# Will this change to a Trainium2 kernel pass its check?

The kernel runs 3 model parts in a row (fnetl, yuan, dsdec) on the 8 cores of one Trainium2 chip. It is written with Tile and Bass and kept as a source tree under src/, which a build step joins into one file. The check builds it, runs it in the instruction-level simulator with the race detector on, and compares the outputs with a reference. The source before the change passes.

## The change

~~~diff
--- a/src/common/exchange.py
+++ b/src/common/exchange.py
@@ -29,30 +29,35 @@
             yield
             assert not self.sems, f"{len(self.sems)} sends are missing"
             self.opened = None
-    def send(self, *parts):
+    def send(self, *parts, also=()):
         if not self.opened:
             with self.over(*(part.dst for part in parts)):
-                self._send(parts)
+                self._send(parts, also)
         else:
-            self._send(parts)
+            self._send(parts, also)
         self.tc.no_sync_barrier()
-    def _send(self, parts):
-        cc, waits = self.opened, []
-        for part in parts:
-            arrived = self.sems.pop(0)
-            if part.slot:
-                self._to_root(cc, arrived, part)
-            else:
-                waits.append((part, arrived, cc.remote_dma_broadcast_einops(part.dst, part.src, remote_sem=arrived, **part.form)))
-        for part, arrived, step in waits:
-            cc.wait_inc(arrived, step, acquire=[part.dst])
-    def _to_root(self, cc, arrived, part):
+    def _send(self, parts, also):
+        cc, parts = self.opened, [(part, self.sems.pop(0)) for part in parts]
+        rooted = [(part, arrived) for part, arrived in parts if part.slot]
+        steps = [
+            (part, arrived, cc.remote_dma_broadcast_einops(part.dst, part.src, remote_sem=arrived, **part.form))
+            for part, arrived in parts
+            if not part.slot
+        ]
+        for part, arrived, step in steps:
+            cc.wait_inc(arrived, step, acquire=[part.dst, *also], block_collective=bool(rooted))
+            also = ()
+        if rooted:
+            self._to_root(cc, rooted)
+    def _to_root(self, cc, parts):
         for arm in self.tc.SwitchCoreId([mybir.EngineType.Pool], n=ARMS):
             rank, root = place_of(arm)
             engines = get_dma_mask_from_physical(int(arm), root.phys)
-            cc.remote_dma(part.slot(rank), part.src, remote_sem=arrived, pid=root.pnc, routing_id=root.rid, dma_engine_mask=engines)
+            for part, arrived in parts:
+                cc.remote_dma(part.slot(rank), part.src, remote_sem=arrived, pid=root.pnc, routing_id=root.rid, dma_engine_mask=engines)
             if rank == 0:
-                cc.wait_inc(arrived, sum(masks_to_root(arm)), acquire=[part.dst])
+                for part, arrived in parts:
+                    cc.wait_inc(arrived, sum(masks_to_root(arm)), acquire=[part.dst])
     def on_root(self, engines):
         for arm in self.tc.SwitchCoreId(engines, n=ARMS):
             if place_of(arm)[0] == 0:
--- a/src/common/plan.py
+++ b/src/common/plan.py
@@ -93,7 +93,8 @@
     "SG": ("W9", 0, (128, 2, 320), bf),
     "Y1T0": ("W8", 0, (128, 8, 40), bf),
     "Y1T1": ("W8", 640, (128, 8, 40), bf),
-    "Y1G": ("B", 0, (40, 8, 2, 1024), bf),
+    "Y1G0": ("D", 0, (40, 8, 1024), bf),
+    "Y1G1": ("B", 0, (40, 8, 1024), bf),
     "Y1R0": ("W11", 0, (128, 1024), bf),
     "Y1R1": ("W11", 2048, (128, 1024), bf),
     "XM": ("W11", 0, (128, 16, 24), bf),
@@ -139,6 +140,6 @@
     "MX3": ("W13", 2112, (128, 2, 24), bf),
     "LNT": ("W13", 2208, (128, 5, 3), bf),
     "PD": ("W13", 2240, (128, 3), bf),
-    "LNB": ("D", 14592, (128, 512), bf),
+    "LNB": ("W1", 1536, (3, 512), bf),
 }
 
--- a/src/dsdec/stage_ffn.py
+++ b/src/dsdec/stage_ffn.py
@@ -31,7 +31,6 @@
                 nc.scalar.preload_act_table(ACTF.Silu)
                 act.hold(nc.vector, known)
                 dve.tick(nc.vector.tensor_copy(a["X4"][:], x4))
-                pe.hold(nc.sync)
             if m % 3 == 2:
                 full.append(pe.tick(ins))
         dve.chain()
--- a/src/schedule.py
+++ b/src/schedule.py
@@ -25,11 +25,13 @@
     yuan(kit)
     dsdec(kit)
     assert not kit.stream.pending, kit.stream.pending[0].key
-def gather_halves(kit, name, *more):
-    kit.exchange.send(*(gather(flat(kit.arena[f"{name}{part}"]), kit.arena[f"IN{part}"][:]) for part in range(2)), *more)
+def gather_halves(kit, name, *more, also=()):
+    halves = (gather(flat(kit.arena[f"{name}{part}"]), kit.arena[f"IN{part}"][:]) for part in range(2))
+    kit.exchange.send(*halves, *more, also=also)
 def scatter_parts(kit):
     kit.exchange.send(*(scatter(kit.arena[f"OUT{part}"][:], kit.arena[f"SUM{part}"][:]) for part in range(2)))
 def store(kit, out, rows):
+    out = out.rearrange("(r p) f -> p r f", r=8)
     for _ in kit.exchange.on_root([mybir.EngineType.SP]):
         kit.nc.sync.dma_start(out, rows)
 def fnetl(kit):
@@ -44,11 +46,11 @@
     prepare.turn_angles(kit, (0, 1))
     prepare.zero_short_block(kit)
     stage_attention.run(kit)
-    store(kit, kit.outs[0][:, :].rearrange("(r p) f -> p r f", r=8), a["Y0G"][:])
     with kit.exchange.over(*a.get("SUM0", "SUM1", "IN0", "IN1", "RATE")):
         scatter_parts(kit)
         yuan_norm.run(kit)
-        gather_halves(kit, "H2T", gather(a["LNR"][:, 80:120], a["RATE"][:]))
+        gather_halves(kit, "H2T", gather(a["LNR"][:, 80:120], a["RATE"][:]), also=[a["Y0G"][:]])
+    store(kit, kit.outs[0][:, :], a["Y0G"][:])
     yuan_ffn.run(kit)
     last_rows = [gather(a["P24"][:, part].rearrange("p m t -> p (m t)"), a[f"GX{part}"][:]) for part in range(2)]
     rows = [scatter(a[f"OUT{part}"][:], a[f"IN{part}"][:]) for part in range(2)]
@@ -62,16 +64,19 @@
     stage_queries.run(kit)
     send(scatter_tokens(a["QS"][:], a["GQ"][:]))
     stage_finish.run(kit, 0)
-    stage_attend.run(kit)
-    send(*(scatter_rows(a["CTX"][32 * b : 32 * b + 16, :], a["GC"][8 * b : 8 * b + 8]) for b in range(3)))
+    rows = [to_root(a[f"Y1R{h}"][:40, :], a[f"Y1G{h}"][:], lambda r, h=h: a[f"Y1G{h}"][:, r, :]) for h in range(2)]
+    contexts = [scatter_rows(a["CTX"][32 * b : 32 * b + 16, :], a["GC"][8 * b : 8 * b + 8]) for b in range(3)]
+    with kit.exchange.over(a["Y1G0"], *(part.dst for part in contexts)):
+        send(rows[0])
+        stage_attend.run(kit)
+        store(kit, kit.outs[1][:, :1024], a["Y1G0"][:])
+        send(*contexts)
     stage_finish.run(kit, 1)
     stage_out.run(kit)
-    y1 = a["Y1G"]
-    rows = [to_root(a[f"Y1R{h}"][:40, :], y1[:], lambda r, h=h: y1[:, r, h, :]) for h in range(2)]
-    send(gather(flat(a["OS"]), a["GO"][:]), *rows)
+    send(gather(flat(a["OS"]), a["GO"][:]), rows[1])
+    store(kit, kit.outs[1][:, 1024:], a["Y1G1"][:])
     dsdec_ffn.run(kit)
     send(*(to_root(flat(a[f"FS{part}"]), a[f"IN{part}"][:], lambda r, part=part: a[f"IN{part}"][:, r, 0:192]) for part in range(2)))
-    store(kit, kit.outs[1][:, :].rearrange("(r p) (h f) -> p r h f", r=8, h=2), y1[:])
     dsdec_finish.run(kit)
     for part in range(2):
         cols = slice(1024 * part, 1024 * part + 1024)
~~~

## Review

The diff moves Y1G0 to region D at offset 0, Y1G1 to B and LNB to W1 at 1536 in src/common/plan.py. Which other tiles does the plan place in D, B and W1, and at which offsets and sizes?

~~~text
$ cat -n src/common/plan.py | sed -n '1,80p'
1	from concourse import mybir
2	bf, f32 = mybir.dt.bfloat16, mybir.dt.float32
3	REGIONS = {
4	    "K": 7552,
5	    "A": 44032,
6	    "B": 32768,
7	    "C": 24576,
8	    "D": 16384,
9	    "F": 27648,
10	    "H": 12288,
11	    "OUT": 10240,
12	    "IN": 10240,
13	    "W1": 2560,
14	    "W2": 6144,
15	    "W6": 4864,
16	    "W7": 1280,
17	    "W8": 1280,
18	    "W9": 1664,
19	    "W11": 4096,
20	    "W12": 768,
21	    "W13": 2304,
22	}
23	PLACES = {
24	    "CB": ("K", 0, (128, 640), bf),
25	    "ONES_B": ("K", 1280, (128, 128), bf),
26	    "IDF": ("K", 1536, (128, 128), f32),
27	    "VECB": ("K", 2048, (128, 108), bf),
28	    "YGA": ("K", 2272, (128, 16), f32),
29	    "EPS": ("K", 2336, (128, 1), f32),
30	    "TURN3": ("K", 2368, (128, 2), bf),
31	    "COS2": ("K", 2400, (128, 320), bf),
32	    "SIN2": ("K", 3040, (128, 320), bf),
33	    "M3": ("K", 3680, (128, 128), bf),
34	    "STAT": ("K", 4064, (128, 64), f32),
35	    "LNR": ("K", 4320, (128, 160), f32),
36	    "GCR": ("K", 4960, (3, 512), bf),
37	    "QP": ("K", 5984, (128, 5, 3, 32), bf),
38	    "MASK": ("K", 7488, (128, 1), f32),
39	    "ZERO": ("K", 6976, (128, 256), bf),
40	    "X": ("A", 0, (128, 5, 1024), bf),
41	    "CD": ("A", 10240, (128, 8, 1024), bf),
42	    "SD": ("A", 26624, (128, 8, 1024), bf),
43	    "CT": ("C", 0, (128, 2, 640), bf),
44	    "X1R": ("C", 0, (128, 8, 80), f32),
45	    "CTT": ("C", 2560, (128, 5, 160), bf),
46	    "PT": ("C", 4160, (128, 8, 2, 80), bf),
47	    "XO": ("C", 6720, (128, 1024), bf),
48	    "TABF": ("C", 8768, (128, 512), f32),
49	    "VECR": ("C", 10816, (128, 128), bf),
50	    "CSN": ("C", 11584, (80, 2, 4, 64), bf),
51	    "Y0R": ("C", 13120, (128, 1024), bf),
52	    "H1": ("C", 15360, (128, 4, 640), bf),
53	    "WU1": ("D", 0, (128, 8, 512), bf),
54	    "WD1": ("D", 8192, (128, 4, 1024), bf),
55	    "FOLD": ("H", 0, (128, 4, 256), bf),
56	    "VS": ("W1", 0, (128, 8, 80), f32),
57	    "CV": ("W2", 0, (128, 8, 80), f32),
58	    "SQ": ("W2", 2560, (128, 8, 80), bf),
59	    "X1B0": ("W2", 3840, (128, 4, 80), bf),
60	    "X1B1": ("W2", 4480, (128, 4, 80), bf),
61	    "VB": ("W7", 0, (128, 8, 80), bf),
62	    "Y0T": ("W8", 0, (128, 8, 80), bf),
63	    "Y0G": ("F", 0, (80, 8, 1024), bf),
64	    "SUM0": ("H", 2048, (128, 8, 320), bf),
65	    "SUM1": ("H", 7168, (128, 8, 320), bf),
66	    "OUT0": ("OUT", 0, (128, 8, 320), bf),
67	    "OUT1": ("OUT", 5120, (128, 8, 320), bf),
68	    "IN0": ("IN", 0, (128, 8, 320), bf),
69	    "IN1": ("IN", 5120, (128, 8, 320), bf),
70	    "WG": ("A", 0, (128, 16, 688), bf),
71	    "WU": ("A", 22016, (128, 16, 688), bf),
72	    "WQ": ("B", 0, (128, 16, 256), bf),
73	    "WK": ("B", 8192, (128, 16, 256), bf),
74	    "WV": ("B", 16384, (128, 16, 256), bf),
75	    "WO": ("B", 24576, (128, 2, 2048), bf),
76	    "WDN": ("C", 0, (128, 6, 2048), bf),
77	    "ZN": ("W12", 0, (128, 8, 40), bf),
78	    "GZ": ("IN", 0, (128, 8, 320), bf),
79	    "GZC": ("IN", 5120, (128, 8, 320), bf),
80	    "PTT": ("D", 0, (128, 2, 3, 320), bf),
~~~

Lines 6 to 62 give D 16384 bytes, B 32768 and W1 2560; Y1G0 takes 8*1024*2 = 16384, so all of D, and PTT starts at D 0. Hazard one: another live D tile under Y1G0. Hazard two: WQ, WK or others in B under Y1G1. Hazard three: W1 tiles under LNB. What do lines 80 to 145 place in D, B and W1?

~~~text
$ cat -n src/common/plan.py | sed -n '80,150p'
80	    "PTT": ("D", 0, (128, 2, 3, 320), bf),
81	    "V": ("D", 3840, (128, 3, 256), bf),
82	    "P": ("D", 5376, (128, 2, 3, 320), bf),
83	    "QK": ("D", 9216, (128, 4, 320), bf),
84	    "AB": ("D", 11776, (128, 2, 2, 320), bf),
85	    "MIX": ("D", 14336, (128, 2, 320), bf),
86	    "X2": ("W1", 0, (128, 16, 40), f32),
87	    "GT": ("W2", 0, (128, 2, 2, 320), bf),
88	    "RATE": ("W7", 0, (128, 8, 40), f32),
89	    "SQ2": ("W2", 2560, (128, 16, 40), bf),
90	    "H2T0": ("W2", 3840, (128, 8, 40), bf),
91	    "H2T1": ("W2", 4480, (128, 8, 40), bf),
92	    "HID": ("W6", 0, (128, 6, 320), bf),
93	    "SG": ("W9", 0, (128, 2, 320), bf),
94	    "Y1T0": ("W8", 0, (128, 8, 40), bf),
95	    "Y1T1": ("W8", 640, (128, 8, 40), bf),
96	    "Y1G": ("B", 0, (40, 8, 2, 1024), bf),
97	    "Y1R0": ("W11", 0, (128, 1024), bf),
98	    "Y1R1": ("W11", 2048, (128, 1024), bf),
99	    "XM": ("W11", 0, (128, 16, 24), bf),
100	    "P24": ("W7", 0, (128, 2, 8, 24), bf),
101	    "WG3": ("A", 0, (128, 16, 684), bf),
102	    "WU3": ("A", 21888, (128, 16, 684), bf),
103	    "LATT": ("B", 0, (128, 4, 3, 1024), bf),
104	    "ROTT": ("B", 24576, (128, 3, 1024), bf),
105	    "WQ3": ("D", 0, (128, 16, 384), bf),
106	    "WKV": ("D", 12288, (128, 16, 72), bf),
107	    "LAT": ("F", 0, (128, 3, 8, 512), bf),
108	    "ROT": ("F", 24576, (128, 3, 8, 64), bf),
109	    "WUK": ("H", 0, (128, 4, 256), bf),
110	    "WUV": ("H", 2048, (128, 4, 256), bf),
111	    "WUKT": ("B", 30720, (128, 2, 512), bf),
112	    "WO3": ("H", 4096, (128, 2, 2048), bf),
113	    "GX0": ("W2", 0, (128, 8, 192), bf),
114	    "GX1": ("W2", 3072, (128, 8, 192), bf),
115	    "X3T": ("W12", 0, (128, 16, 24), bf),
116	    "GO": ("OUT", 0, (128, 8, 384), bf),
117	    "X4": ("W1", 0, (128, 16, 24), f32),
118	    "DR": ("W2", 0, (128, 576), f32),
119	    "SQ3": ("W2", 2560, (128, 16, 24), bf),
120	    "H3T": ("W2", 3840, (128, 16, 24), bf),
121	    "PR": ("W6", 0, (128, 1040), bf),
122	    "PRT": ("W6", 2080, (128, 9, 96), bf),
123	    "CTX": ("W6", 3808, (128, 512), bf),
124	    "OS": ("W7", 0, (128, 16, 24), bf),
125	    "Y2T": ("W8", 0, (128, 16, 24), bf),
126	    "SG3": ("W9", 0, (128, 6, 24), bf),
127	    "GT3": ("W2", 0, (128, 2, 6, 24), f32),
128	    "FS0": ("W9", 576, (128, 8, 24), bf),
129	    "FS1": ("W9", 960, (128, 8, 24), bf),
130	    "HID3": ("W9", 1344, (128, 6, 24), bf),
131	    "Y2R0": ("W11", 0, (128, 1024), bf),
132	    "Y2R1": ("W11", 2048, (128, 1024), bf),
133	    "QS": ("OUT", 0, (24, 1224), bf),
134	    "GQ": ("OUT", 2464, (24, 1224), bf),
135	    "KT": ("W13", 0, (128, 3), bf),
136	    "GC": ("OUT", 6144, (24, 2, 512), bf),
137	    "GCT": ("W13", 1152, (128, 2, 4, 24), bf),
138	    "QB": ("W13", 1920, (128, 4, 24), bf),
139	    "MX3": ("W13", 2112, (128, 2, 24), bf),
140	    "LNT": ("W13", 2208, (128, 5, 3), bf),
141	    "PD": ("W13", 2240, (128, 3), bf),
142	    "LNB": ("D", 14592, (128, 512), bf),
143	}
~~~

Lines 80 to 143 show WQ3 and WKV (D 0 to 14592) under Y1G0, LATT (B 0 to 24576) under Y1G1, X2 (16*40*4 = 2560) under LNB at W1 1536, while X4 (16*24*4 = 1536) ends at 1536. XM and Y1R0 share W11 0. Which stages run, in which order, around the sends that the hunk in src/schedule.py moves?

~~~text
$ cat -n src/schedule.py | sed -n '1,80p'
1	from concourse import mybir
2	from src.common.exchange import gather, scatter, scatter_rows, scatter_tokens, to_root
3	from src.common.kit import Kit
4	from src.dsdec import config as dsdec_config
5	from src.dsdec import loads as dsdec_loads
6	from src.dsdec import stage_attend, stage_cache, stage_enter, stage_out, stage_queries
7	from src.dsdec import stage_ffn as dsdec_ffn
8	from src.dsdec import stage_finish as dsdec_finish
9	from src.fnetl import config as fnetl_config
10	from src.fnetl import loads as fnetl_loads
11	from src.fnetl import stage_ffn, stage_norm, stage_rows
12	from src.yuan import config as yuan_config
13	from src.yuan import loads as yuan_loads
14	from src.yuan import prepare, stage_attention, stage_finish
15	from src.yuan import stage_ffn as yuan_ffn
16	from src.yuan import stage_norm as yuan_norm
17	def spec():
18	    return {**fnetl_config.SPEC, **yuan_config.SPEC, **dsdec_config.SPEC}
19	def flat(t):
20	    return t[:].rearrange("p m t -> p (m t)")
21	def run(tc, ins, outs):
22	    kit = Kit(tc, ins, outs)
23	    kit.stream.plan(fnetl_loads.plan(kit), yuan_loads.plan(kit), dsdec_loads.plan(kit))
24	    fnetl(kit)
25	    yuan(kit)
26	    dsdec(kit)
27	    assert not kit.stream.pending, kit.stream.pending[0].key
28	def gather_halves(kit, name, *more):
29	    kit.exchange.send(*(gather(flat(kit.arena[f"{name}{part}"]), kit.arena[f"IN{part}"][:]) for part in range(2)), *more)
30	def scatter_parts(kit):
31	    kit.exchange.send(*(scatter(kit.arena[f"OUT{part}"][:], kit.arena[f"SUM{part}"][:]) for part in range(2)))
32	def store(kit, out, rows):
33	    for _ in kit.exchange.on_root([mybir.EngineType.SP]):
34	        kit.nc.sync.dma_start(out, rows)
35	def fnetl(kit):
36	    stage_rows.run(kit, kit.nc.scalar.partition_id())
37	    gather_halves(kit, "X1B")
38	    stage_ffn.run(kit)
39	    scatter_parts(kit)
40	    stage_norm.run(kit)
41	def yuan(kit):
42	    a, send = kit.arena, kit.exchange.send
43	    send(gather(flat(a["ZN"]), a["GZ"][:]), to_root(a["Y0R"][:80, :], a["Y0G"][:], lambda r: a["Y0G"][:, r, :]))
44	    prepare.turn_angles(kit, (0, 1))
45	    prepare.zero_short_block(kit)
46	    stage_attention.run(kit)
47	    store(kit, kit.outs[0][:, :].rearrange("(r p) f -> p r f", r=8), a["Y0G"][:])
48	    with kit.exchange.over(*a.get("SUM0", "SUM1", "IN0", "IN1", "RATE")):
49	        scatter_parts(kit)
50	        yuan_norm.run(kit)
51	        gather_halves(kit, "H2T", gather(a["LNR"][:, 80:120], a["RATE"][:]))
52	    yuan_ffn.run(kit)
53	    last_rows = [gather(a["P24"][:, part].rearrange("p m t -> p (m t)"), a[f"GX{part}"][:]) for part in range(2)]
54	    rows = [scatter(a[f"OUT{part}"][:], a[f"IN{part}"][:]) for part in range(2)]
55	    send(*last_rows, *rows)
56	def dsdec(kit):
57	    nc, a, send = kit.nc, kit.arena, kit.exchange.send
58	    stage_cache.prepare_weights(kit)
59	    stage_cache.turn_sequence(kit, 1)
60	    stage_cache.turn_sequence(kit, 2)
61	    stage_enter.run(kit)
62	    stage_queries.run(kit)
63	    send(scatter_tokens(a["QS"][:], a["GQ"][:]))
64	    stage_finish.run(kit, 0)
65	    stage_attend.run(kit)
66	    send(*(scatter_rows(a["CTX"][32 * b : 32 * b + 16, :], a["GC"][8 * b : 8 * b + 8]) for b in range(3)))
67	    stage_finish.run(kit, 1)
68	    stage_out.run(kit)
69	    y1 = a["Y1G"]
70	    rows = [to_root(a[f"Y1R{h}"][:40, :], y1[:], lambda r, h=h: y1[:, r, h, :]) for h in range(2)]
71	    send(gather(flat(a["OS"]), a["GO"][:]), *rows)
72	    dsdec_ffn.run(kit)
73	    send(*(to_root(flat(a[f"FS{part}"]), a[f"IN{part}"][:], lambda r, part=part: a[f"IN{part}"][:, r, 0:192]) for part in range(2)))
74	    store(kit, kit.outs[1][:, :].rearrange("(r p) (h f) -> p r h f", r=8, h=2), y1[:])
75	    dsdec_finish.run(kit)
76	    for part in range(2):
77	        cols = slice(1024 * part, 1024 * part + 1024)
78	        nc.sync.dma_start(kit.outs[2][:, cols], a[f"Y2R{part}"][:24, :])
~~~

The lines of src/common/plan.py show the shared places; the diff also rewrites send, _send and _to_root in src/common/exchange.py. How do over, the semaphores and on_root work there, and which acquire did each wait carry before the change?

~~~text
$ cat -n src/common/exchange.py | sed -n '1,80p'
1	from contextlib import contextmanager
2	from typing import NamedTuple
3	from concourse import mybir
4	from concourse.libnrt import PhysicalAddress, get_dma_mask_from_physical, logical_to_physical_core_id
5	CORES = [list(range(8))]
6	ARMS = 128
7	class Part(NamedTuple):
8	    src: object
9	    dst: object
10	    form: dict
11	    slot: object = None
12	def gather(src, dst):
13	    return Part(src, dst, dict(repeat="R p f -> S p R f"))
14	def scatter(src, dst):
15	    return Part(src, dst, dict(rearrange="R p S f -> S p R f"))
16	def scatter_tokens(src, dst):
17	    return Part(src, dst, dict(rearrange="R (S b) c -> S (b R) c"))
18	def scatter_rows(src, dst):
19	    return Part(src, dst, dict(rearrange="R (S h) c -> S R h c"))
20	def to_root(src, dst, slot):
21	    return Part(src, dst, {}, slot)
22	class Exchange:
23	    def __init__(self, tc):
24	        self.tc, self.opened, self.sems = tc, None, []
25	    @contextmanager
26	    def over(self, *outs):
27	        with self.tc.collective(replica_groups=CORES, shared_outs=[out[:] for out in outs], sems=len(outs)) as cc:
28	            self.opened, self.sems = cc, list(cc.sems)
29	            yield
30	            assert not self.sems, f"{len(self.sems)} sends are missing"
31	            self.opened = None
32	    def send(self, *parts):
33	        if not self.opened:
34	            with self.over(*(part.dst for part in parts)):
35	                self._send(parts)
36	        else:
37	            self._send(parts)
38	        self.tc.no_sync_barrier()
39	    def _send(self, parts):
40	        cc, waits = self.opened, []
41	        for part in parts:
42	            arrived = self.sems.pop(0)
43	            if part.slot:
44	                self._to_root(cc, arrived, part)
45	            else:
46	                waits.append((part, arrived, cc.remote_dma_broadcast_einops(part.dst, part.src, remote_sem=arrived, **part.form)))
47	        for part, arrived, step in waits:
48	            cc.wait_inc(arrived, step, acquire=[part.dst])
49	    def _to_root(self, cc, arrived, part):
50	        for arm in self.tc.SwitchCoreId([mybir.EngineType.Pool], n=ARMS):
51	            rank, root = place_of(arm)
52	            engines = get_dma_mask_from_physical(int(arm), root.phys)
53	            cc.remote_dma(part.slot(rank), part.src, remote_sem=arrived, pid=root.pnc, routing_id=root.rid, dma_engine_mask=engines)
54	            if rank == 0:
55	                cc.wait_inc(arrived, sum(masks_to_root(arm)), acquire=[part.dst])
56	    def on_root(self, engines):
57	        for arm in self.tc.SwitchCoreId(engines, n=ARMS):
58	            if place_of(arm)[0] == 0:
59	                yield arm
60	def place_of(arm):
61	    rank = arm.logical % 8
62	    return rank, PhysicalAddress.from_phys(logical_to_physical_core_id(arm.logical - rank, arm.node_id_4))
63	def masks_to_root(arm):
64	    cores = [logical_to_physical_core_id(arm.logical + r, arm.node_id_4) for r in range(8)]
65	    return [get_dma_mask_from_physical(core, int(arm)).bit_count() for core in cores]
~~~

Lines 40 to 76 of src/schedule.py and 32 to 55 of src/common/exchange.py show the old order: the root's wait_inc in _to_root came before the waits for broadcast parts; now it comes after them, and the broadcast waits take block_collective where the send also has rooted parts. Hazard four: a wait that blocks sends; hazard five: Y0G acquired outside its collective. Where do the libraries define block_collective, shared_outs, wait_inc and no_sync_barrier?

~~~text
$ grep -rnE 'block_collective|shared_outs|def (wait_inc|no_sync_barrier|collective|remote_dma|remote_dma_broadcast_einops)\b' lib/concourse
(library or docs, not printed)
~~~

The list pointed to lib/concourse/tile.py lines 727 to 806 for wait_inc and lines 607 to 716 for its conditions. With block_collective=bool(rooted) and the acquire [part.dst, *also], which instructions wait, which accesses are ordered after them, and may acquire name Y0G, which src/schedule.py line 48 does not put into that collective?

~~~text
$ cat -n lib/concourse/tile.py | sed -n '729,808p'
(library or docs, not printed)
~~~

Lines 737 to 782 say that a wait_inc on one of the collective's own slots, not a kept semaphore, and without block_collective executes nothing itself, while later accesses of acquire wait for the arrivals; block_collective makes a Pool wait that holds this collective's later sends; whether acquire may name Y0G they do not show. Hazard six: the store of Y0G now comes after yuan_norm, and LAT lies in F over Y0G. Which lines touch LNB, X2, X4, LAT, Y1R, D weights, stream?

~~~text
$ grep -rnE '"(LNB|X2|X4|LAT|ROT|WQ3|WKV|Y1R[^"]*|XM|WUKT|QS)"|Y1R|Y1G|\.stream\.|def (hold|tick|need|take|load)|hold\(nc\.sync' src
src/schedule.py:23:    kit.stream.plan(fnetl_loads.plan(kit), yuan_loads.plan(kit), dsdec_loads.plan(kit))
src/schedule.py:27:    assert not kit.stream.pending, kit.stream.pending[0].key
src/schedule.py:63:    send(scatter_tokens(a["QS"][:], a["GQ"][:]))
src/schedule.py:69:    y1 = a["Y1G"]
src/schedule.py:70:    rows = [to_root(a[f"Y1R{h}"][:40, :], y1[:], lambda r, h=h: y1[:, r, h, :]) for h in range(2)]
src/common/section.py:10:        self.kit.stream.enter(self)
src/common/lines.py:6:    def tick(self, instruction):
src/common/lines.py:10:    def hold(self, engine, count=None):
src/common/stream.py:47:    def hold(self, engine, *keys):
src/common/constants.py:42:    kit.stream.aside(engine, loads + extra)
src/common/constants.py:44:    nc, dve, a, hold = kit.nc, kit.dve, kit.arena, kit.stream.hold
src/common/constants.py:53:    kit.stream.hold(nc.tensor, "VECR")
src/common/plan.py:86:    "X2": ("W1", 0, (128, 16, 40), f32),
src/common/plan.py:96:    "Y1G": ("B", 0, (40, 8, 2, 1024), bf),
src/common/plan.py:97:    "Y1R0": ("W11", 0, (128, 1024), bf),
src/common/plan.py:98:    "Y1R1": ("W11", 2048, (128, 1024), bf),
src/common/plan.py:99:    "XM": ("W11", 0, (128, 16, 24), bf),
src/common/plan.py:105:    "WQ3": ("D", 0, (128, 16, 384), bf),
src/common/plan.py:106:    "WKV": ("D", 12288, (128, 16, 72), bf),
src/common/plan.py:107:    "LAT": ("F", 0, (128, 3, 8, 512), bf),
src/common/plan.py:108:    "ROT": ("F", 24576, (128, 3, 8, 64), bf),
src/common/plan.py:111:    "WUKT": ("B", 30720, (128, 2, 512), bf),
src/common/plan.py:117:    "X4": ("W1", 0, (128, 16, 24), f32),
src/common/plan.py:133:    "QS": ("OUT", 0, (24, 1224), bf),
src/common/plan.py:142:    "LNB": ("D", 14592, (128, 512), bf),
src/common/layout.py:4:def load(kit, place, name, pieces=1):
src/build.py:158:def load(name):
src/build.py:175:    def needs(a, b, seen):  # whether loading a needs b loaded first
src/fnetl/stage_rows.py:14:        kit.stream.feed(until="WD1")
src/fnetl/stage_ffn.py:83:        kit.stream.feed(until="CSN", after=(pe, 3))
src/fnetl/dft.py:7:    nc, a, pe, act, dve, hold = kit.nc, kit.arena, kit.pe, kit.act, kit.dve, kit.stream.hold
src/fnetl/stage_norm.py:15:        kit.stream.feed(16, after=(pe, full[1]))
src/dsdec/stage_enter.py:17:        kit.stream.feed(32.5, after=(pe, pe.n))
src/dsdec/stage_cache.py:30:        jobs = [(a["WUKT"][:, h, :], [a["WUK"][:, k, 128 * h : 128 * h + 128] for k in range(KC)], 128) for h in range(2)]
src/dsdec/stage_cache.py:33:        s.ends(pe, *a.get("WUK", "LAT", "ROT", "CB"))
src/dsdec/stage_cache.py:34:        s.ends(act, *a.get("WUKT", "LATT", "ROTT"))
src/dsdec/stage_cache.py:35:        s.ends(dve, *a.get("WUKT", "LATT", "ROTT", "QP", "M3", "TURN3"))
src/dsdec/stage_cache.py:40:        tiles = [a["LAT"][:, b, t, cols(k)] for t in range(TILES)]
src/dsdec/stage_cache.py:42:    return jobs + [(a["ROTT"][:64, b, :], [a["ROT"][:, b, t, :] for t in range(TILES)], 64)]
src/dsdec/stage_cache.py:48:        s.ends(pe, *a.get("LAT", "ROT", "CB"))
(75 lines in all)
~~~

The output stopped at 39 of 75 lines, so the readers of X2, LNB and the loader of LAT are not shown yet; it did show feed calls and sections that end with lists of tiles. Hazard three (LNB in W1 over X2) and six (LAT over Y0G) are open. Which lines touch X2, LNB, X4, which lines load LAT, and where is the stream fed?

~~~text
$ grep -rnE 'X2"|LNB|lnb|"X4"|feed\(|Load\(|"LAT", *[a-z0-9]|hold\(nc\.sync|def run|Y1T\{|x2\b' src/yuan
src/yuan/stage_ffn.py:7:def run(kit):
src/yuan/stage_ffn.py:30:                kit.stream.feed(until="WO3", after=(pe, pe.tick(ins)))
src/yuan/stage_ffn.py:51:        kit.stream.feed(10.8, after=(pe, full))
src/yuan/stage_attention.py:5:def run(kit):
src/yuan/stage_attention.py:10:        kit.stream.feed(until="WU", after=(pe, 2))
src/yuan/enter.py:7:def run(kit, s, written, total):
src/yuan/stage_finish.py:5:def run(kit, part):
src/yuan/stage_finish.py:8:        y, rows_out = a[f"Y1T{part}"], a[f"Y1R{part}"]
src/yuan/stage_finish.py:11:        n = dve.tick(nc.vector.tensor_tensor(y[:], bank, a["X2"][:, KZ * part : KZ * part + KZ, :], ADD))
src/yuan/stage_finish.py:21:        s.ends(dve, y, a["X2"])
src/yuan/loads.py:7:        Load("CSN", csn, csn[:, c], kit.ins[name][:, :].rearrange("(i p) e -> p i e", i=4))
src/yuan/loads.py:19:    out += [Load("WDN", wd, wd[:, k, :], src[128 * k : 128 * k + 128, :]) for k in range(5)]
src/yuan/loads.py:20:    return out + [Load("WDN", wd, wd[at : at + HID - 640, 5, :], src[640:HID, :]) for at in (0, 64)]
src/yuan/stage_norm.py:7:def run(kit):
src/yuan/stage_norm.py:26:            dve.tick(nc.vector.tensor_copy(a["X2"][:, m, :], bank))
src/yuan/stage_norm.py:34:        late = a["X2"][:, :, LATE:]
src/yuan/stage_norm.py:41:        s.ends(dve, *a.get("XM", "MASK", "X2", "VECB"))
src/yuan/attend.py:75:def run(kit, s):
~~~

The same question for src/dsdec, where the diff removes pe.hold(nc.sync) from stage_ffn.py and where the tiles LNB, X4 and LAT of the plan likely have their writers: which lines there touch LNB, X4, X2, LAT loads, feed and nc.sync?

~~~text
$ grep -rnE 'X2"|LNB|lnb|"X4"|feed\(|"LAT"|"WQ3"|nc\.sync|\bWKV|Y1R|mybir\.EngineType|gpsimd' src/dsdec
src/dsdec/stage_enter.py:17:        kit.stream.feed(32.5, after=(pe, pe.n))
src/dsdec/stage_cache.py:33:        s.ends(pe, *a.get("WUK", "LAT", "ROT", "CB"))
src/dsdec/stage_cache.py:40:        tiles = [a["LAT"][:, b, t, cols(k)] for t in range(TILES)]
src/dsdec/stage_cache.py:48:        s.ends(pe, *a.get("LAT", "ROT", "CB"))
src/dsdec/stage_ffn.py:33:                dve.tick(nc.vector.tensor_copy(a["X4"][:], x4))
src/dsdec/stage_ffn.py:34:                pe.hold(nc.sync)
src/dsdec/stage_ffn.py:64:        s.ends(dve, *a.get("X4", "H3T", "LNR", "VECB", "SG3", "GT3", "HID3"))
src/dsdec/stage_finish.py:13:            n = dve.tick(nc.vector.tensor_tensor(a["Y2T"][:, m, :], total.rearrange("p (m t) -> p m t", m=KD // 2), a["X4"][:, m, :], ADD))
src/dsdec/stage_finish.py:23:        s.ends(dve, *a.get("X4", "Y2T"))
src/dsdec/stage_attend.py:88:                p, lat = prt[:, t, 32 * b : 32 * b + 32], a["LAT"][:, b, t, :]
src/dsdec/stage_attend.py:90:                p, lat = prt[:MINE, t, 32 * b : 32 * b + 32], a["LNB"][:MINE, :]
src/dsdec/stage_attend.py:99:        kit.stream.feed(until="WD3", after=(pe, pe.n))
src/dsdec/stage_attend.py:113:        s.ends(pe, *a.get("QP", "LATT", "ROTT", "GQ", "CB", "LNB", "M3", "KT", "LNT", "PR", "PD", "PRT", "LAT"))
src/dsdec/stage_attend.py:115:        s.ends(dve, *a.get("QP", "KT", "LNB", "GCR", "LNT", "STAT", "PR", "PD", "PRT", "CB"))
src/dsdec/loads.py:8:        out += [Load("LAT", a["LAT"], a["LAT"][:, b, t : t + 4], whole[:, t : t + 4]) for t in (0, 4)]
src/dsdec/loads.py:21:    out += layout.load(kit, "WQ3", "dsdec_w_q") + layout.load(kit, "WKV", "dsdec_w_kv")
src/dsdec/stage_queries.py:15:                w = a["WQ3"][:, k, first : first + count]
src/dsdec/stage_queries.py:26:            ins = nc.tensor.matmul(down, h[:, k, :], a["WKV"][:, k, :], start=k == 0, stop=k == KD - 1)
src/dsdec/stage_queries.py:47:        s.ends(pe, *a.get("SQ3", "ONES_B", "H3T", "WQ3", "WKV", "WUKT", "QB", "M3"))
src/dsdec/new_token.py:24:        ins = nc.vector.scalar_tensor_tensor(a["LNB"][:MINE, at], piece, rate, a["GCR"][:, at], ALU.mult, ALU.mult)
src/dsdec/new_token.py:37:        nc.tensor.transpose(out[:, 4 * k : 4 * k + 3], a["LNB"][:MINE, cols(k)], a["CB"][:MINE, :MINE])
~~~

Line 11 of src/yuan/stage_finish.py reads X2 for columns KZ*part on, and src/dsdec/new_token.py line 24 writes LNB, new at W1 1536 inside X2; stage_finish.run(kit, 1) follows stage_attend. How does the arena make tiles from PLACES (one tensor per region or one per name), and where is new_token called?

~~~text
$ grep -rnE 'new_token|PLACES|REGIONS|class Arena|arena =|Arena\(|def (__getitem__|get|take|alloc|at|open)\b|alloc_|sbuf_tensor|raw_|MINE =|\bKZ\b.*=|tile_pool|from_address|\.view\(' src
src/common/section.py:18:    def at(self, sem, value, tensors):
src/common/kit.py:15:        self.arena = Arena(nc)
src/common/arena.py:2:from src.common.plan import PLACES, REGIONS
src/common/arena.py:5:class Arena:
src/common/arena.py:8:        total = sum(REGIONS.values())
src/common/arena.py:9:        nc.alloc_sbuf_tensor("arena", [128, total], mybir.dt.uint8, align_bytes=64)
src/common/arena.py:12:        for name, size in REGIONS.items():
src/common/arena.py:17:        self.banks = [nc.alloc_psum_tensor(f"bank{i}", [128, BANK], mybir.dt.float32) for i in range(8)]
src/common/arena.py:18:    def __getitem__(self, name):
src/common/arena.py:21:            region, offset, shape, dtype = PLACES[name]
src/common/arena.py:25:            assert offset + size <= REGIONS[region], (name, offset + size, REGIONS[region])
src/common/arena.py:26:            self.placed[name] = self.nc.alloc_sbuf_tensor_at(name, list(shape), dtype, offset=self.start[region] + offset)
src/common/arena.py:28:    def get(self, *names):
src/common/lines.py:4:        self.sem = tc.alloc_semaphore(f"line_{name}")
src/common/stream.py:10:        self.sems = [tc.alloc_semaphore(f"stream_{i}") for i in range(RING)]
src/common/stream.py:15:        self.side, self.side_count = tc.alloc_semaphore("stream_side"), 0
src/common/plan.py:3:REGIONS = {
src/common/plan.py:23:PLACES = {
src/dsdec/config.py:2:MINE = B // 8
src/dsdec/stage_attend.py:3:from src.dsdec import new_token
src/dsdec/stage_attend.py:97:        new_token.latent_row(kit, 5, 6)
src/dsdec/stage_attend.py:98:        made = new_token.key_column(kit, 7)
src/dsdec/stage_attend.py:103:        turned = new_token.turned(kit, made, 7, 3)
src/yuan/config.py:4:KZ = KD // 2
~~~

src/common/arena.py line 26 places each name as its own tensor with alloc_sbuf_tensor_at over one arena, and src/dsdec/stage_attend.py lines 97 and 98 call new_token, so LNB is written before stage_finish.run(kit, 1) reads X2. Does the library check which tensor last wrote the bytes that are read, or are overlapping tensors plain addresses?

~~~text
$ grep -rnE 'def alloc_sbuf_tensor_at|another tensor|other tensor'"'"'?s?|stale (read|tile|data)|overwritten by|(last|since) written (by|through)|read.{0,30}(uninit|unwritten)|clobber' lib/concourse
(library or docs, not printed)
~~~

The list pointed to lib/concourse/bass_interp_rust.pyi lines 461 and 462: by default, a read of bytes last written through another tensor raises. For part 1, X2 columns 8 to 15 lie at W1 8*40*4 = 1280 to 2560, LNB at 1536 to 1536+512*2 = 2560. Which columns and partitions of LNB does new_token write, on which engine?

~~~text
$ cat -n src/dsdec/new_token.py | sed -n '1,45p'
1	from concourse import mybir
2	from src.common.layout import cols
3	from src.dsdec.config import B, DOWN, HEAD_ROW, KC, LATENT, MINE
4	ACTF, ALU, BF = mybir.ActivationFunctionType, mybir.AluOpType, mybir.dt.bfloat16
5	FIRST = 7 * DOWN
6	def latent_row(kit, first_bank, rest_bank):
7	    nc, a, pe, act, dve = kit.nc, kit.arena, kit.pe, kit.act, kit.dve
8	    down = a["GQ"][:, 2 * HEAD_ROW :]
9	    first, rest = a.bank(first_bank, FIRST, rows=MINE), a.bank(rest_bank, DOWN, rows=MINE)
10	    for r in range(8):
11	        out = first[:, DOWN * r : DOWN * r + DOWN] if r < 7 else rest
12	        ins = nc.tensor.matmul(out, a["CB"][:B, r:B:8], down, start=True, stop=True)
13	    pe.hold(nc.scalar, pe.tick(ins))
14	    total, log, rate = a["STAT"][:MINE, 48:50], a["STAT"][:MINE, 50:51], a["STAT"][:MINE, 51:52]
15	    pieces = ((slice(0, FIRST), first), (slice(FIRST, LATENT), rest[:, : LATENT - FIRST]))
16	    for j, (at, piece) in enumerate(pieces):
17	        act.tick(nc.scalar.activation(a["DR"][:MINE, at], piece, ACTF.Square, accum_out=total[:, j : j + 1]))
18	    act.hold(nc.vector)
19	    dve.hold(nc.scalar, dve.tick(nc.vector.tensor_reduce(rate, total, mybir.AxisListType.X, ALU.add)))
20	    act.tick(nc.scalar.activation(log, rate, ACTF.Ln, bias=a["EPS"][:MINE], scale=1.0 / LATENT))
21	    act.chain()
22	    act.hold(nc.vector, act.tick(nc.scalar.activation(rate, log, ACTF.Exp, scale=-0.5)))
23	    for at, piece in pieces:
24	        ins = nc.vector.scalar_tensor_tensor(a["LNB"][:MINE, at], piece, rate, a["GCR"][:, at], ALU.mult, ALU.mult)
25	    return dve.tick(ins)
26	def key_column(kit, bank):
27	    nc, a, pe, dve = kit.nc, kit.arena, kit.pe, kit.dve
28	    out = a.bank(bank, B, rows=64, dtype=BF)
29	    key = a["GQ"][:, 2 * HEAD_ROW + DOWN - 64 :]
30	    pe.hold(nc.vector, pe.tick(nc.tensor.transpose(out, key, a["CB"][:B, :B])))
31	    return dve.tick(nc.vector.tensor_copy(a["KT"][:64, :], out[:, 7:B:8]))
32	def turned(kit, made, turned_bank, key_bank):
33	    nc, a, pe, dve = kit.nc, kit.arena, kit.pe, kit.dve
34	    dve.hold(nc.tensor, made)
35	    out = a.bank(turned_bank, 4 * KC, dtype=BF)
36	    for k in range(KC):
37	        nc.tensor.transpose(out[:, 4 * k : 4 * k + 3], a["LNB"][:MINE, cols(k)], a["CB"][:MINE, :MINE])
38	    key = a.bank(key_bank, MINE, rows=64)
39	    ins = nc.tensor.matmul(key, a["M3"][:64, 0:64], a["KT"][:64, :], start=True, stop=True)
40	    pe.hold(nc.vector, pe.tick(ins))
41	    nc.vector.tensor_copy(a["LNT"][:, 0:KC, :], out.rearrange("p (k b) -> p k b", b=4)[:, :, 0:3])
42	    return dve.tick(nc.vector.tensor_copy(a["LNT"][:64, KC, :], key))
~~~

The lines show that new_token.py line 24 writes LNB on the vector engine, at partitions 0 to 2 (MINE = 24/8 = 3 likely) and, by the slices of line 15, columns 0 to LATENT. X2 and LNB are separate tensors, so the overlap is decided. pe.hold(nc.sync) and slot order also stay open. Does the run stop at the read of X2?

## Verdict

1. The change sends Y1R0 to the root's Y1G0 in D before stage_attend, and moves LNB from D 14592 to W1 1536 to free D.
2. LNB over X2 (weighs most): X2 (plan.py line 86) fills W1 0 to 16*40*4 = 2560; the new LNB covers 1536 to 2560. X4 ends at 16*24*4 = 1536, which fits, but X2 is still live: yuan/stage_finish.py line 11 reads columns KZ*part to KZ*part+KZ, for part 1 bytes 1280 to 2560. stage_attend (lines 97, 98) calls new_token, whose line 24 writes LNB, and schedule.py runs stage_finish.run(kit, 1) after it. Before, LNB lay in D and left X2 whole. Ordering does not help: the order itself puts the write before the read.
3. arena.py line 26 makes each name its own tensor, and the simulator by default raises on bytes last written through another tensor, so this is likely a bad read rather than wrong values.
4. Y1G0 over WQ3 and WKV: stage_queries reads them before the collective opens; the ready signal was not read, so open, likely safe.
5. LAT over Y0G: the loads are likely fed in yuan_ffn (lines 30, 51), after the moved store; open, low weight.
6. block_collective waits count broadcasts sent before them, none of the rooted sends, so no cycle was seen. The acquire of Y0G and the removed pe.hold(nc.sync) stay open, with low weight.

Forecast: bad read.

## The check

~~~text
tile_stack_fnetl_yuan_dsdec.py: 41 modules, 1846 lines
E   concourse.bass_interp.WorkerFailure: Worker process crashed during simulation: 1 (exit code 1), 2 (exit code 1), 3 (exit code 1), 4 (exit code 1), 5 (exit code 1), 6 (exit code 1), 7 (exit code 1), 8 (exit code 1)
E   Worker 1 raised RuntimeError: Attempt to read data for sbuf tensor timed_kernel/X2_1722 (id: 80) accessed memory that's potentially conflicting with
E     - timed_kernel/LNB_3007 (debug: Some(OpDebugInfo(OpDebugInfoData { op_name: None, tensorizer_id: None, filename: Some("tile_stack_fnetl_yuan_dsdec.py"), lineno: Some(245), bass_funcname: Some("common_arena__Arena.__getitem__"), kernel_name: Some("test_tile_stack_fnetl_yuan_dsdec:timed_kernel"), 
E    [len(self.mem_ids) = 126]
E   caused by RuntimeError: in instruction I-3202: OpDebugInfo(OpDebugInfoData { op_name: None, tensorizer_id: None, filename: Some("tile_stack_fnetl_yuan_dsdec.py"), lineno: Some(1620), bass_funcname: Some("yuan_stage_finish__run"), kernel_name: Some("test_tile_stack_fnetl_yuan_dsdec:timed_kernel"), 
E   (The other workers' errors are in this exception's `raised`, and on stderr.)
1 failed
~~~

## Finding the cause

The run stopped at the read of X2 in yuan_stage_finish against LNB, as the last lines suggested, so LNB needs another place that is free from latent_row to the end of stage_attend. W9 (1664 bytes) holds SG and later SG3, FS0, FS1 and HID3. Which lines read or write these tiles?

~~~text
$ grep -rnE '"(SG|SG3|HID3|FS0|FS1)"|FS\{' src
src/schedule.py:79:    send(*(to_root(flat(a[f"FS{part}"]), a[f"IN{part}"][:], lambda r, part=part: a[f"IN{part}"][:, r, 0:192]) for part in range(2)))
src/common/plan.py:93:    "SG": ("W9", 0, (128, 2, 320), bf),
src/common/plan.py:127:    "SG3": ("W9", 0, (128, 6, 24), bf),
src/common/plan.py:129:    "FS0": ("W9", 576, (128, 8, 24), bf),
src/common/plan.py:130:    "FS1": ("W9", 960, (128, 8, 24), bf),
src/common/plan.py:131:    "HID3": ("W9", 1344, (128, 6, 24), bf),
src/dsdec/stage_ffn.py:13:        dve.tick(zero_tail(nc.vector, a["HID3"]))
src/dsdec/stage_ffn.py:40:            gate, up, gated = a["GT3"][:rows, 0, blocks, :], a["GT3"][:rows, 1, blocks, :], a["SG3"][:rows, blocks, :]
src/dsdec/stage_ffn.py:46:            made = dve.tick(nc.vector.tensor_tensor(a["HID3"][:rows, blocks, :], gated, up, MULT))
src/dsdec/stage_ffn.py:54:                    ins = nc.tensor.matmul(out[:, m, :], w, a["HID3"][:, k, :], start=k == 0, stop=k == len(FT) - 1)
src/dsdec/stage_ffn.py:58:            line.tick(copy(a[f"FS{part}"][:], out))
src/dsdec/stage_ffn.py:59:            s.ends(line, a[f"FS{part}"])
src/dsdec/stage_ffn.py:61:        s.ends(pe, *a.get("X3T", "GO", "CB", "SQ3", "ONES_B", "WG3", "WU3", "HID3", "WDN"))
src/dsdec/stage_ffn.py:62:        s.ends(act, *a.get("SQ3", "LNR", "EPS", "SG3", "GT3"))
src/dsdec/stage_ffn.py:63:        s.ends(dve, *a.get("X4", "H3T", "LNR", "VECB", "SG3", "GT3", "HID3"))
src/yuan/stage_ffn.py:36:            (gate, up), scaled, gated = outputs(m), a["GT"][:count, m % 2], a["SG"][:count, m % 2, :]
src/yuan/stage_ffn.py:79:        s.ends(act, a["SG"])
src/yuan/stage_ffn.py:80:        s.ends(dve, *a.get("SG", "HID"))
~~~

The same crash leaves open how a section orders its first write to a tile such as LNB after older accesses of the same bytes. What do the lines of src/common/section.py, which the earlier list named, do on entering and with ends?

~~~text
$ cat -n src/common/section.py | sed -n '1,60p'
1	class Section:
2	    def __init__(self, kit, name):
3	        self.kit, self.done = kit, {}
4	        self.guard = kit.tc.tile_critical(name=name, done=self.done)
5	    def __enter__(self):
6	        for line in self.kit.lines:
7	            line.n = 0
8	        self.kit.arena.touched.clear()
9	        self.kit.arena.used.clear()
10	        self.kit.stream.enter(self)
11	        self.guard.__enter__()
12	        return self
13	    def ends(self, line, *tensors):
14	        self.at(line.sem, line.n, tensors)
15	    def ends_all(self, *lines):
16	        for line in lines:
17	            self.ends(line, *(self.kit.arena.banks[i] for i in sorted(self.kit.arena.touched)))
18	    def at(self, sem, value, tensors):
19	        self.done.setdefault((sem, value), []).extend(t[:] for t in tensors)
20	    def last(self):
21	        for line in self.kit.lines:
22	            if line.n:
23	                line.chain()
24	                line.tick(line.engine.nop())
25	                self.at(line.sem, line.n, ())
26	    def __exit__(self, *exc):
27	        listed = {t.name for tensors in self.done.values() for t in tensors}
28	        missing = {name for name in self.kit.arena.used if self.kit.arena.placed[name].name not in listed}
29	        assert exc[0] or not missing, f"done= leaves out {sorted(missing)}: the section would drain"
30	        for line in self.kit.lines:
31	            assert exc[0] or not line.n or (line.sem, line.n) in self.done, "last() is missing"
32	        return self.guard.__exit__(*exc)
~~~

The crash fixes the overlap at LNB and X2; the life of LNB is still to be bounded. In src/dsdec/stage_attend.py, where lines 97 to 103 call new_token, which entry waits does the section declare and which tiles are in use beside LNB?

~~~text
$ cat -n src/dsdec/stage_attend.py | sed -n '60,118p'
60	    dve.tick(nc.vector.reciprocal(rate, whole))
61	    fresh = dve.tick(nc.vector.tensor_scalar_mul(a["PD"][:ROWS, :], a["CB"][:ROWS, BLOCKS : BLOCKS + 3], a["PR"][:ROWS, 1024:1025]))
62	    return done, fresh, rate
63	def context(kit, done, fresh):
64	    nc, a, pe, act, dve = kit.nc, kit.arena, kit.pe, kit.act, kit.dve
65	    ident, prt = a["CB"], a["PRT"]
66	    moved = []
67	    for half in range(2):
68	        act.hold(nc.tensor, done[half])
69	        turned = a.bank(3 + half, 4 * ROWS, dtype=BF)
70	        for t in range(4):
71	            at = 128 * (4 * half + t)
72	            ins = nc.tensor.transpose(turned[:, ROWS * t : ROWS * t + ROWS], a["PR"][:ROWS, at : at + 128], ident[:ROWS, :ROWS])
73	        line, engine = (act, nc.scalar) if half else (dve, nc.vector)
74	        copy = nc.scalar.copy if half else nc.vector.tensor_copy
75	        pe.hold(engine, pe.tick(ins))
76	        moved.append((line, line.tick(copy(prt[:, 4 * half : 4 * half + 4, :].rearrange("p t r -> p (t r)"), turned))))
77	    dve.hold(nc.tensor, fresh)
78	    last = a.bank(5, ROWS, rows=MINE, dtype=BF)
79	    pe.hold(nc.vector, pe.tick(nc.tensor.transpose(last, a["PD"][:ROWS, :], ident[:ROWS, :ROWS])))
80	    moved.append((dve, dve.tick(nc.vector.tensor_copy(prt[:MINE, TILES, :], last))))
81	    for t in range(TILES + 1):
82	        if t % 4 == 0:
83	            line, count = moved[t // 4]
84	            line.hold(nc.tensor, count)
85	        for b in range(MINE):
86	            out = a.bank(6, 512)[32 * b : 32 * b + 32, :]
87	            if t < TILES:
88	                p, lat = prt[:, t, 32 * b : 32 * b + 32], a["LAT"][:, b, t, :]
89	            else:
90	                p, lat = prt[:MINE, t, 32 * b : 32 * b + 32], a["LNB"][:MINE, :]
91	            ins = nc.tensor.matmul(out, p, lat, start=t == 0, stop=t == TILES)
92	    return pe.tick(ins)
93	def run(kit):
94	    nc, a, pe, act, dve = kit.nc, kit.arena, kit.pe, kit.act, kit.dve
95	    with kit.section("dsdec_attend") as s:
96	        placed = place_queries(kit, (0, 1))
97	        new_token.latent_row(kit, 5, 6)
98	        made = new_token.key_column(kit, 7)
99	        kit.stream.feed(until="WD3", after=(pe, pe.n))
100	        for line, count in placed:
101	            line.hold(nc.tensor, count)
102	        counts = [scores(kit, 0)]
103	        turned = new_token.turned(kit, made, 7, 3)
104	        counts.append(scores(kit, 1))
105	        dve.hold(nc.tensor, turned)
106	        counts.append(new_score(kit))
107	        done, fresh, rate = softmax(kit, counts)
108	        pe.hold(nc.scalar, context(kit, done, fresh))
109	        dve.hold(nc.scalar)
110	        act.tick(nc.scalar.mul(a["CTX"][:ROWS, :], a.bank(6, 512, rows=ROWS), rate))
111	        s.ends(act, a["CTX"])
112	        s.last()
113	        s.ends(pe, *a.get("QP", "LATT", "ROTT", "GQ", "CB", "LNB", "M3", "KT", "LNT", "PR", "PD", "PRT", "LAT"))
114	        s.ends(act, *a.get("QP", "DR", "STAT", "EPS", "PR", "PRT"))
115	        s.ends(dve, *a.get("QP", "KT", "LNB", "GCR", "LNT", "STAT", "PR", "PD", "PRT", "CB"))
116	        s.ends_all(pe, act, dve)
~~~

The lists show W9 held by SG in src/yuan/stage_ffn.py and by SG3, FS and HID3 in src/dsdec/stage_ffn.py, thus free in stage_attend of those tiles. Section hands tile_critical a name and a done dict, and no entry waits. stage_attend line 99 feeds loads up to WD3: which places do the loads in src/dsdec/loads.py fill, and does one lie in W9 or D?

~~~text
$ cat -n src/dsdec/loads.py | sed -n '1,40p'
1	from src.common import layout
2	from src.common.stream import Load
3	from src.dsdec.config import HID, KC, MINE, TILES
4	def cache(kit):
5	    a, ins, out = kit.arena, kit.ins, []
6	    for b in range(MINE):
7	        whole = ins["dsdec_lat_past"][b].rearrange("(p t) c -> p t c", t=TILES)
8	        out += [Load("LAT", a["LAT"], a["LAT"][:, b, t : t + 4], whole[:, t : t + 4]) for t in (0, 4)]
9	    rot = ins["dsdec_rot_past"][:, :, :].rearrange("b (p t) c -> p b t c", t=TILES)
10	    return out + [Load("ROT", a["ROT"], a["ROT"][:], rot)]
11	def angles(kit):
12	    t, out = kit.arena["TURN3"], []
13	    for c, name in enumerate(("dsdec_cos", "dsdec_sin")):
14	        out += [Load("TURN3", t, t[32 * h : 32 * h + 32, c : c + 1], kit.ins[name][:, :].rearrange("o e -> e o")) for h in range(2)]
15	    return out
16	def latent(kit, place, name):
17	    return Load(place, kit.arena[place], kit.arena[place][:], kit.ins[name][:, :, :].rearrange("(k p) h e -> p k (h e)", k=KC))
18	def plan(kit):
19	    a, ins, out = kit.arena, kit.ins, angles(kit) + cache(kit)
20	    out += [latent(kit, "WUK", "dsdec_w_uk"), latent(kit, "WUV", "dsdec_w_uv")]
21	    out += layout.load(kit, "WQ3", "dsdec_w_q") + layout.load(kit, "WKV", "dsdec_w_kv")
22	    out.append(Load("GCR", a["GCR"], a["GCR"][:, :], ins["dsdec_g_c"][:].unsqueeze(0).to_broadcast([3, 512])))
23	    src = ins["dsdec_w_o"]
24	    out += [Load("WO3", a["WO3"], a["WO3"][:, h, :], src[128 * h : 128 * h + 128, :]) for h in range(2)]
25	    gate, up = layout.load(kit, "WG3", "dsdec_w_gate", 4), layout.load(kit, "WU3", "dsdec_w_up", 4)
26	    for pair in zip(gate, up):
27	        out += pair
28	    wd, src = a["WDN"], ins["dsdec_w_down"]
29	    out += [Load("WD3", wd, wd[:, k, :], src[128 * k : 128 * k + 128, :]) for k in range(5)]
30	    return out + [Load("WD3", wd, wd[: HID - 640, 5, :], src[640:HID, :])]
~~~

The lists also leave open the removed pe.hold(nc.sync), which the diff takes from line 34 of the old src/dsdec/stage_ffn.py. Which instructions of that section follow it, and does one on nc.sync depend on the tensor engine there?

~~~text
$ cat -n src/dsdec/stage_ffn.py | sed -n '1,64p'
1	from concourse import mybir
2	from src.common import norm
3	from src.common.layout import cols, zero_tail
4	from src.dsdec import small_norm
5	from src.dsdec.config import B, FT, KD
6	ACTF, MULT = mybir.ActivationFunctionType, mybir.AluOpType.mult
7	def run(kit):
8	    nc, a, pe, act, dve = kit.nc, kit.arena, kit.pe, kit.act, kit.dve
9	    with kit.section("dsdec_ffn") as s:
10	        ident, total = a["CB"][:, :128], a.bank(0, KD * B)
11	        nc.tensor.matmul(total, ident, a["X3T"][:], start=True, stop=False)
12	        kit.warm(s, 4, 3)
13	        dve.tick(zero_tail(nc.vector, a["HID3"]))
14	        for r in range(8):
15	            ins = nc.tensor.matmul(total, ident, a["GO"][:, r, :], start=False, stop=r == 7)
16	        x4 = total.rearrange("p (m t) -> p m t", m=KD)
17	        pe.hold(nc.vector, pe.tick(ins))
18	        scaled = small_norm.scaled(kit, s, x4, "dsdec_g_m")
19	        dve.hold(nc.scalar, scaled)
20	        dve.hold(nc.tensor, scaled)
21	        gates, ups = ([a.bank(bank, 3 * B).rearrange("p (m t) -> p m t", m=3) for bank in banks] for banks in ((1, 6), (2, 7)))
22	        tail, full = FT[5][1], []
23	        for m, (first, count) in enumerate(FT):
24	            at = 64 if count == tail else 0
25	            outs = (gates[m // 3][:count, m % 3, :], "WG3"), (ups[m // 3][at : at + count, m % 3, :], "WU3")
26	            for k in range(KD):
27	                for out, name in outs:
28	                    ins = nc.tensor.matmul(out, a[name][:, k, first : first + count], a["H3T"][:, k, :], start=k == 0, stop=k == KD - 1)
29	            if m == 0:
30	                known, rate = small_norm.rate(kit, x4, a.bank(5, B))
31	                nc.scalar.preload_act_table(ACTF.Silu)
32	                act.hold(nc.vector, known)
33	                dve.tick(nc.vector.tensor_copy(a["X4"][:], x4))
34	            if m % 3 == 2:
35	                full.append(pe.tick(ins))
36	        dve.chain()
37	        for half, rows, at, m in ((0, 128, 0, slice(0, 3)), (1, 128, 0, slice(0, 2)), (1, tail, 64, slice(2, 3))):
38	            pe.hold(nc.vector, full[half])
39	            blocks, count = slice(m.start + 3 * half, m.stop + 3 * half), m.stop - m.start
40	            gate, up, gated = a["GT3"][:rows, 0, blocks, :], a["GT3"][:rows, 1, blocks, :], a["SG3"][:rows, blocks, :]
41	            over = norm.over(rate[:rows], count)
42	            dve.hold(nc.scalar, dve.tick(nc.vector.tensor_tensor(gate, gates[half][:rows, m, :], over, MULT)))
43	            dve.tick(nc.vector.tensor_tensor(up, ups[half][at : at + rows, m, :], over, MULT))
44	            act.hold(nc.vector, act.tick(nc.scalar.activation(gated, gate, ACTF.Silu)))
45	            dve.chain()
46	            made = dve.tick(nc.vector.tensor_tensor(a["HID3"][:rows, blocks, :], gated, up, MULT))
47	        s.ends(pe, a["H3T"])
48	        dve.hold(nc.tensor, made)
49	        for part in range(2):
50	            out = a.bank(3 + part, KD // 2 * B).rearrange("p (m t) -> p m t", m=KD // 2)
51	            for m in range(KD // 2):
52	                for k in range(len(FT)):
53	                    w = a["WDN"][:, k, cols(KD // 2 * part + m)]
54	                    ins = nc.tensor.matmul(out[:, m, :], w, a["HID3"][:, k, :], start=k == 0, stop=k == len(FT) - 1)
55	            line, engine = (act, nc.scalar) if part else (dve, nc.vector)
56	            copy = nc.scalar.copy if part else nc.vector.tensor_copy
57	            pe.hold(engine, pe.tick(ins))
58	            line.tick(copy(a[f"FS{part}"][:], out))
59	            s.ends(line, a[f"FS{part}"])
60	        s.last()
61	        s.ends(pe, *a.get("X3T", "GO", "CB", "SQ3", "ONES_B", "WG3", "WU3", "HID3", "WDN"))
62	        s.ends(act, *a.get("SQ3", "LNR", "EPS", "SG3", "GT3"))
63	        s.ends(dve, *a.get("X4", "H3T", "LNR", "VECB", "SG3", "GT3", "HID3"))
64	        s.ends_all(pe, act, dve)
~~~

The lists name src/common/stream.py as the feeder of loads, and its engine is not printed yet. On which engine are loads issued, and what does the stream wait for, with the root store of Y1G0 now after stage_attend, whose line 99 feeds the last planned loads, those of WD3?

~~~text
$ cat -n src/common/stream.py | sed -n '1,70p'
1	from collections import namedtuple
2	RING = 12
3	Load = namedtuple("Load", "key target dst src")
4	Ticket = namedtuple("Ticket", "section sem value")
5	def kilobytes(load):
6	    return load.dst.free_nbytes() / 1024
7	class Stream:
8	    def __init__(self, tc):
9	        self.nc = tc.nc
10	        self.sems = [tc.alloc_semaphore(f"stream_{i}") for i in range(RING)]
11	        self.counts = [0] * RING
12	        self.turn = 0
13	        self.section = None
14	        self.pending, self.tickets = [], {}
15	        self.side, self.side_count = tc.alloc_semaphore("stream_side"), 0
16	    def enter(self, section):
17	        self.section, self.counts, self.side_count = section, [0] * RING, 0
18	    def plan(self, *lists):
19	        for loads in lists:
20	            self.pending += loads
21	    def feed(self, size=None, *, until=None, after=None):
22	        if after:
23	            after[0].hold(self.nc.sync, after[1])
24	        if until:
25	            size = sum(map(kilobytes, self.pending[: 1 + max(i for i, x in enumerate(self.pending) if x.key == until)]))
26	        while self.pending and size >= kilobytes(self.pending[0]) - 0.01:
27	            load = self.pending.pop(0)
28	            size -= kilobytes(load)
29	            self.start(load)
30	    def aside(self, engine, loads):
31	        for load in loads:
32	            engine.dma_start(load.dst, load.src).then_inc(self.side, 16)
33	        self.side_count += 16 * len(loads)
34	        for load in loads:
35	            self.section.at(self.side, self.side_count, (load.target,))
36	            self.tickets[load.key] = [Ticket(self.section, self.side, self.side_count)]
37	    def start(self, load):
38	        engine = self.nc.sync
39	        i = self.turn % RING
40	        self.turn += 1
41	        if self.counts[i]:
42	            engine.wait_ge(self.sems[i], self.counts[i])
43	        engine.dma_start(load.dst, load.src).then_inc(self.sems[i], 16)
44	        self.counts[i] += 16
45	        self.section.at(self.sems[i], self.counts[i], (load.target,))
46	        self.tickets.setdefault(load.key, []).append(Ticket(self.section, self.sems[i], self.counts[i]))
47	    def hold(self, engine, *keys):
48	        for ticket in (t for key in keys for t in self.tickets[key]):
49	            if ticket.section is self.section:
50	                engine.wait_ge(ticket.sem, ticket.value)
~~~

Lines 8 to 30 of src/dsdec/loads.py put no load into W9. After the lines read, stage_ffn.py holds no nc.sync instruction, and stream.py issues the loads that feed starts on nc.sync, behind waits of its own. Both other accesses to W9, SG before and SG3, FS and HID3 after, lie outside stage_attend. Does the run pass with LNB at W9 0?

The message names a read of X2 in yuan_stage_finish that found bytes of LNB. The change moved LNB in src/common/plan.py from D 14592 to W1 1536, so it covers W1 1536 to 1536+512*2 = 2560, while X2 fills 0 to 16*40*4 = 2560. In src/schedule.py stage_attend runs before stage_finish.run(kit, 1). In stage_attend, new_token.py line 24 writes LNB on partitions up to MINE; then line 11 of src/yuan/stage_finish.py reads X2 for part 1, bytes 1280 to 2560, and meets LNB there. X4, the later tile in W1, ends at 1536, which fits the choice of offset, but X2 was still live. LNB needs a place that is free during stage_attend and outside D.

~~~diff
--- a/src/common/plan.py
+++ b/src/common/plan.py
@@ -140,6 +140,6 @@
     "MX3": ("W13", 2112, (128, 2, 24), bf),
     "LNT": ("W13", 2208, (128, 5, 3), bf),
     "PD": ("W13", 2240, (128, 3), bf),
-    "LNB": ("W1", 1536, (3, 512), bf),
+    "LNB": ("W9", 0, (3, 512), bf),
 }
 
~~~

The kernel likely passes: LNB takes W9 0 to 1024, SG is done in the earlier yuan_ffn section, SG3, FS0, FS1 and HID3 start in the later dsdec_ffn section, and X2 keeps its bytes. Y1G0 keeps D and its early send.

~~~text
tile_stack_fnetl_yuan_dsdec.py: 41 modules, 1846 lines
Relative error of output 0 in the simulator: 2.731e-03
Relative error of output 1 in the simulator: 6.372e-03
Relative error of output 2 in the simulator: 7.368e-03
1 passed
~~~

## Why

The change moved LNB in src/common/plan.py from D 14592 to W1 1536, so its 1024 bytes per partition end at 2560, inside X2 (W1 0 to 2560). In src/schedule.py stage_attend runs before stage_finish.run(kit, 1): src/dsdec/new_token.py line 24 writes LNB, then src/yuan/stage_finish.py line 11 reads X2, for part 1 from byte 1280 on. The changed kernel stopped at a read of X2 in yuan_stage_finish, potentially conflicting with LNB. With LNB alone moved to W9 0 and the rest of the change kept, the check passed, which isolates the placement as the cause. In these runs the kernel failed with LNB written over bytes of X2 that a later stage still read, and passed with LNB outside X2, at W9 0.

Read before the verdict: src/common/plan.py:1-80, src/common/plan.py:80-150, src/schedule.py:1-80, src/common/exchange.py:1-80, lib/concourse/tile.py:729-808, src/dsdec/new_token.py:1-45.
